# Will this change to a Trainium2 kernel pass its check?

The kernel runs 3 model parts in a row (mamba780, stable3, mt5d) on the 8 cores of one Trainium2 chip. It is written with Tile and Bass and kept as a source tree under src/, which a build step joins into one file. The check builds it, runs it in the instruction-level simulator with the race detector on, and compares the outputs with a reference. The source before the change passes.

## The change

~~~diff
--- a/src/common/consts.py
+++ b/src/common/consts.py
@@ -33,13 +33,9 @@
         nc.gpsimd.affine_select(out=self.halves[:], in_=self.halves[:], pattern=[[-1, 128]], compare_op=ALU.is_ge, fill=0.0, base=63, channel_multiplier=64)
 def late_consts(kit):
     nc, consts = kit.nc, kit.consts
-    consts.mask16 = kit.sbuf("mask16", [128, 16], F32)
-    nc.gpsimd.memset(consts.mask16[:], 1.0)
-    nc.gpsimd.affine_select(out=consts.mask16[:], in_=consts.mask16[:], pattern=[[-8, 16]], compare_op=ALU.is_ge, fill=0.0, base=0, channel_multiplier=1)
-    nc.gpsimd.affine_select(out=consts.mask16[:], in_=consts.mask16[:], pattern=[[8, 16]], compare_op=ALU.is_ge, fill=0.0, base=7, channel_multiplier=-1)
-    consts.fours = kit.sbuf("fours", [128, 4, 8], BF16)
-    own = consts.ident[:].rearrange("p (h g b) -> p h b g", h=4, b=4)
-    nc.gpsimd.tensor_tensor(out=consts.fours[:], in0=own[:, 0], in1=own[:, 1], op=ALU.add)
-    for h in (2, 3):
-        nc.gpsimd.tensor_tensor(out=consts.fours[:], in0=consts.fours[:], in1=own[:, h], op=ALU.add)
+    consts.spread = kit.sbuf("spread", [128, 4, 8, 4, 4], BF16)
+    nc.gpsimd.memset(consts.spread[:], 0.0)
+    own = consts.ident[:].rearrange("p (h g b) -> p g b h", h=4, b=4)
+    for b in range(4):
+        nc.gpsimd.tensor_copy(consts.spread[:, b, :, b, :], own[:, :, b, :])
 
--- a/src/common/plan.py
+++ b/src/common/plan.py
@@ -9,9 +9,8 @@
     "mask4": (2176, 32),
     "ones": (2208, 32),
     "minus_half": (2240, 32),
-    "mask16": (2272, 64),
-    "fours": (2336, 64),
-    "ones_row": (2400, 256),
-    "halves": (2656, 256),
+    "ones_row": (2272, 256),
+    "halves": (2528, 256),
+    "spread": (2784, 1024),
 }
 
--- a/src/mamba780/intake.py
+++ b/src/mamba780/intake.py
@@ -7,15 +7,14 @@
 def load(kit):
     nc, ins, m = kit.nc, kit.ins, {}
     rows = lambda name: ins["mamba780_" + name][:, :].rearrange("(p k) n -> p k n", k=KD)
-    pid = nc.scalar.partition_id()
     m["x"] = kit.stream.fetch("m.x", [128, D], ins["mamba780_x"][:, :], BF16)
+    pid = kit.pid = nc.sync.partition_id()
+    m["w_pg"] = kit.stream.fetch("m.w_pg", [128, KD, 256], rows("w_u")[:, :, 3072:], BF16)
+    m["w_val"] = kit.stream.fetch("m.w_val", [128, KD, MINE], rows("w_u")[:, :, ds(pid * MINE, MINE)], BF16)
+    m["taps_rows"] = kit.sbuf("m.taps", [TAPS, 640], BF16)
+    taps = ins["mamba780_taps"]
+    kit.stream.load(m["taps_rows"], (m["taps_rows"][:, :MINE], taps[:, ds(pid * MINE, MINE)]), (m["taps_rows"][:, MINE:], taps[:, 3072:]))
     m["w_z"] = kit.stream.fetch("m.w_z", [128, KD, MINE], rows("w_z"), BF16)
-    m["w_pg"] = kit.stream.fetch("m.w_pg", [128, KD, 256], rows("w_u")[:, :, 3072:], BF16)
-    m["taps_rows"] = kit.sbuf("m.taps", [TAPS, 640], BF16)
-    nc.scalar.dma_start(out=m["taps_rows"][:, :MINE], in_=ins["mamba780_taps"][:, ds(pid * MINE, MINE)])
-    nc.scalar.dma_start(out=m["taps_rows"][:, MINE:], in_=ins["mamba780_taps"][:, 3072:])
-    m["w_val"] = kit.sbuf("m.w_val", [128, KD, MINE], BF16)
-    nc.scalar.dma_start(out=m["w_val"][:], in_=rows("w_u")[:, :, ds(pid * MINE, MINE)])
     m["g_a"] = small(kit, "g_a", KD, 0, BF16)
     nc.scalar.dma_start(out=m["g_a"][:], in_=ins["mamba780_g_a"][:].rearrange("(p k) -> p k", k=KD))
     m["w_dt"] = kit.sbuf("m.w_dt", [128, KD, H], BF16)
@@ -30,7 +29,6 @@
     return m
 def load_out(kit, m):
     m["w_o"] = kit.stream.fetch("m.w_o", [128, 24, OUT], kit.ins["mamba780_w_o"][:, :].rearrange("(k p) n -> p k n", p=128), BF16)
-    kit.pid = kit.nc.sync.partition_id()
     m["xres"] = kit.stream.fetch("m.xres", [128, OUT], kit.ins["mamba780_x"][:, ds(kit.pid * OUT, OUT)], BF16)
 def steps_row(kit, m):
     nc = kit.nc
--- a/src/schedule.py
+++ b/src/schedule.py
@@ -27,9 +27,7 @@
     project.gated(kit, m)
     decay.fades(kit, m)
     project.channels(kit, m, project.VALUES, 3)
-    loads.pieces(kit, s, "k", 0, 8)
-    for name in "qkv":
-        loads.projection(kit, s, name)
+    loads.pieces(kit, s, "k", 0, 2)
     intake.scalars(kit, m)
     decay.links(kit, m)
     project.tapped(kit, m, project.VALUES, 3)
@@ -37,35 +35,38 @@
     mix.mixed(kit, m)
     out.gather_mix(kit, m)
     late_consts(kit)
-    keys.units(kit, s, 0, 6, banks=WIDE)
     qkv.window(kit, s, 1)
-    keys.units(kit, s, 6, 12, banks=WIDE)
     qkv.window(kit, s, 2)
-    keys.units(kit, s, 12, 16, banks=WIDE)
-    out.output(kit, m)
+    keys.units(kit, s, 0, 8, banks=WIDE)
+    step = out.output(kit, m)
+    kit.stream.hold(step)
+    loads.pieces(kit, s, "k", 2, 8)
+    for name in "qkv":
+        loads.projection(kit, s, name)
     out.gather_y(kit, m, y0)
     norm.scalars(kit, s)
     mt5d_loads.gain_columns(kit, d)
-    keys.units(kit, s, 16, 32, banks=WIDE)
+    keys.units(kit, s, 8, 24, banks=WIDE)
 def stable3(kit, s, d, y0):
     norm.normed(kit, s, y0)
     loads.pieces(kit, s, "k", 8, 12)
     norm.residual(kit, s, y0)
     qkv.project(kit, s, "q")
     qkv.turned(kit, s, "q")
+    keys.units(kit, s, 24, 28, "s")
     qkv.project(kit, s, "k")
     qkv.queries(kit, s)
     qkv.turned(kit, s, "k")
+    keys.units(kit, s, 28, 32, "s")
     qkv.project(kit, s, "v")
     qkv.fresh(kit, s)
-    loads.pieces(kit, s, "v", 0, 8)
+    loads.pieces(kit, s, "v", 0, 4)
     attention(kit, s, d, y0)
     warm_bank(kit, 4, 14)
     step = stable_out.output(kit, s, 0)
     gather(kit, stable_out.send_y(kit, s, 0))
     kit.stream.hold(step)
     mt5d_loads.heads(kit, d, "q", "k", "v")
-    loads.out_weights(kit, s, 1)
     stable_out.output(kit, s, 1)
     warm_bank(kit, 4, 8)
 def attention(kit, s, d, y0):
@@ -73,24 +74,25 @@
         s[name] = {}
     s["mixT"] = kit.sbuf("s.mixT", [80, 4, 96], BF16)
     scores.scores(kit, s, 0)
-    keys.units(kit, s, 32, 36, banks=(0, 1, 6, 7))
+    keys.units(kit, s, 32, 40, "s")
     scores.softmax(kit, s, 0)
+    mt5d_loads.memory(kit, d)
+    mt5d_loads.heads(kit, d, "ck", "cv")
+    loads.pieces(kit, s, "v", 4, 8)
     scores.scores(kit, s, 1)
-    keys.units(kit, s, 36, 42, banks=(0, 1, 6, 7))
     values.spread(kit, s, 0)
     scores.softmax(kit, s, 1)
-    keys.units(kit, s, 42, 48, banks=(0, 1, 6, 7))
-    mt5d_loads.memory(kit, d)
-    mt5d_loads.heads(kit, d, "ck", "cv")
+    keys.units(kit, s, 40, 48, "s")
     loads.pieces(kit, s, "v", 8, 12)
     loads.out_weights(kit, s, 0)
+    loads.out_weights(kit, s, 1)
     values.spread(kit, s, 1)
     scores.scores(kit, s, 2)
     scores.softmax(kit, s, 2)
+    values.summed(kit, s, 0)
+    values.spread(kit, s, 2)
     memory.transposed(kit, d)
-    values.summed(kit, s, 0)
     memory.keys(kit, d, 0)
-    values.spread(kit, s, 2)
     memory.keys(kit, d, 1)
     values.summed(kit, s, 1)
     for r in range(5):
--- a/src/stable3/plan.py
+++ b/src/stable3/plan.py
@@ -28,7 +28,9 @@
     "s.turn": (_A + 8288, 768),
     "s.raw": (_A + 9056, 512),
     "s.p": (_A + 9568, 1024),
-    **{f"s.diag{i}": (CONST + 2912 + 256 * i, 256) for i in range(3)},
+    "s.diag0": (CONST + 3808, 256),
+    "s.diag1": (ACTS + 17472, 256),
+    "s.diag2": (ACTS + 23840, 256),
     "s.o": (_A + 10848, 160),
     "s.mixT": (_A + 11008, 768),
     "s.res": (_A + 11776, 640),
--- a/src/stable3/scores.py
+++ b/src/stable3/scores.py
@@ -29,10 +29,13 @@
     nc.vector.reciprocal(total, total)
     p = s["P"][i] = kit.sbuf("s.p", [128, STEPS, H, CHUNKS], BF16)
     for h in range(H):
-        nc.vector.tensor_scalar(
+        nc.gpsimd.tensor_scalar(
             out=p[:, :, h, :], in0=raw[:].rearrange("p (j c) -> p j c", j=STEPS), scalar1=total, scalar2=kit.consts.mask4[:, h : h + 1], op0=ALU.mult, op1=ALU.mult
         )
     nc.vector.tensor_tensor(out=fresh, in0=fresh, in1=total, op=ALU.mult)
-    s["pn"][i] = fresh
+    dg = s["dg"][i] = kit.sbuf(f"s.diag{i}", [128, 4, 2, 4, H], BF16)
+    for c in range(4):
+        own = kit.consts.ident[:].rearrange("p (h q c b) -> p c q b h", h=H, q=2, c=4)[:, c]
+        nc.gpsimd.tensor_scalar(out=dg[:, c], in0=own, scalar1=fresh, scalar2=None, op0=ALU.mult)
     nc.vector.memset(s["win"][i][:E, :128, 0], 0.0)
 
--- a/src/stable3/values.py
+++ b/src/stable3/values.py
@@ -1,25 +1,24 @@
-from src.common.types import ALU, BF16
-from src.stable3.config import CHUNKS, EACH, GROUPS, PER, STEPS, E, H
+from src.common.types import BF16
+from src.stable3.config import EACH, GROUPS, PER, STEPS, E, H
 def spread(kit, s, i):
     nc = kit.nc
-    wide = kit.bank(5, f"spread_ps{i}", [128, STEPS, GROUPS])
-    for j in range(STEPS):
-        for b in range(4):
-            weights = s["P"][i][:, j, :, :].rearrange("p h c -> p (h c)")
-            nc.tensor.matmul(wide[32 * b : 32 * b + 32, j, :], lhsT=weights, rhs=kit.consts.fours[:, b, :], start=True, stop=True)
     slots = s["win"][i][:].rearrange("p n w -> p (n w)")
-    for q in range(2):
-        out = slots[:, 2048 * q : 2048 * q + 2048].rearrange("p (c j w) -> p c j w", c=4, j=STEPS)[:, :, :, 16 * q : 16 * q + 16]
-        part = wide[:, :, 4 * q : 4 * q + 4].rearrange("p j c -> p c j").unsqueeze(3).to_broadcast([128, 4, STEPS, 16])
-        mask = kit.consts.mask16[:].unsqueeze(1).unsqueeze(1).to_broadcast([128, 4, STEPS, 16])
-        nc.vector.tensor_tensor(out=out, in0=part, in1=mask, op=ALU.mult)
-    s["dg"][i] = kit.sbuf(f"s.diag{i}", [128, 4, 2, 4, H], BF16)
-    for c in range(4):
-        own = kit.consts.ident[:].rearrange("p (h q c b) -> p c q b h", h=H, q=2, c=4)[:, c]
-        nc.vector.tensor_scalar(out=s["dg"][i][:, c], in0=own, scalar1=s["pn"][i], scalar2=None, op0=ALU.mult)
+    for quarter in range(4):
+        wide = kit.bank(quarter % 2, f"spread_ps{i}{quarter}", [128, 4, 128])
+        steps = range(4 * quarter, 4 * quarter + 4)
+        for j in steps:
+            for b in range(4):
+                weights = s["P"][i][:, j, :, :].rearrange("p h c -> p (h c)")
+                pick = kit.consts.spread[:, b].rearrange("p g b h -> p (g b h)")
+                nc.tensor.matmul(wide[32 * b : 32 * b + 32, j - steps[0], :], lhsT=weights, rhs=pick, start=True, stop=True)
+        for q in range(2):
+            out = slots[:, 2048 * q : 2048 * q + 2048].rearrange("p (c j w) -> p c j w", c=4, j=STEPS)
+            out = out[:, :, steps[0] : steps[0] + 4, 16 * q : 16 * q + 16]
+            part = wide[:, :, 64 * q : 64 * q + 64].rearrange("p j (c n) -> p c j n", c=4)
+            (nc.scalar.copy if quarter % 2 else nc.vector.tensor_copy)(out, part)
 def summed(kit, s, i):
     nc = kit.nc
-    out = kit.bank(i % 2, f"o_ps{i}", [128, E])
+    out = kit.bank(5, f"o_ps{i}", [128, E])
     win = s["win"][i][:].rearrange("p n w -> p (n w)")
     nc.tensor.matmul(out[:], lhsT=s["dg"][i][:].rearrange("p c q b h -> p (c q b h)"), rhs=s["vn"][:, i, :], start=True, stop=False)
     for two in range(0, GROUPS, EACH):
@@ -33,7 +32,7 @@
                 )
     o = kit.sbuf("s.o", [128, E], BF16)
     nc.vector.tensor_copy(o[:], out[:])
-    flat = kit.bank(i % 2, f"o_t{i}", [E, 1, 128], BF16)
+    flat = kit.bank(4, f"o_t{i}", [E, 1, 128], BF16)
     nc.tensor.transpose(flat[:, 0, :], o[:], kit.consts.ident[:])
     mine = s["mixT"][:, :, PER * i : PER * i + PER].rearrange("e h (q c b) -> e c q b h", q=2, c=4)
     rows = flat[:, 0, :].rearrange("e (c q b h) -> e c q b h", c=4, q=2, b=4)
~~~

## Review

The diff moves s.diag0, s.diag1 and s.diag2 to new addresses and adds a constant of 1024 bytes. Which tiles of src/stable3/plan.py lie near the new addresses?

~~~text
$ cat -n src/stable3/plan.py | sed -n '1,60p'
1	from src.common.plan import ACTS, CONST, KT0, KT1, KT2, V0, V1, V2, WIN
2	PIECE = 5120
3	_A = ACTS + 6880
4	SBUF = {
5	    "s.kT0": (KT0, 32768),
6	    "s.kT1": (KT1, 32768),
7	    "s.kT2": (KT2, 32768),
8	    "s.w_q": (KT2, 12800),
9	    "s.w_k": (KT2 + 12800, 12800),
10	    "s.xn": (KT2 + 25600, 3072),
11	    "s.hT": (KT2 + 28672, 3840),
12	    **{f"s.k{i}": (KT1 + 12288 + PIECE * i, PIECE) for i in range(4)},
13	    **{f"s.k{4 + i}": (V0 + PIECE * i, PIECE) for i in range(4)},
14	    **{f"s.k{8 + i}": (V2 + PIECE * i, PIECE) for i in range(4)},
15	    "s.w_v": (V1, 12800),
16	    **{f"s.win{i}": (WIN + 8256 * i, 8256) for i in range(3)},
17	    **{f"s.v{4 * i + q}": (at + PIECE * q, PIECE) for i, at in enumerate((V0, V1, V2)) for q in range(4)},
18	    "s.w_next": (KT0, 6144),
19	    "s.w_rest": (KT0 + 6144, 14336),
20	    "s.all": (ACTS, 6144),
21	    "s.y0": (_A, 5120),
22	    "s.every1": (V2, 3584),
23	    "s.q": (_A + 5120, 640),
24	    "s.k": (_A + 5760, 640),
25	    "s.v": (_A + 6400, 640),
26	    "s.knT": (_A + 7040, 768),
27	    "s.vn": (_A + 7808, 480),
28	    "s.turn": (_A + 8288, 768),
29	    "s.raw": (_A + 9056, 512),
30	    "s.p": (_A + 9568, 1024),
31	    **{f"s.diag{i}": (CONST + 2912 + 256 * i, 256) for i in range(3)},
32	    "s.o": (_A + 10848, 160),
33	    "s.mixT": (_A + 11008, 768),
34	    "s.res": (_A + 11776, 640),
35	    "s.y0_": (_A + 12416, 192),
36	    "s.y1_": (_A + 12608, 448),
37	    "s.every0": (_A + 13056, 1536),
38	    "s.rows": (_A + 14592, 1024),
39	    "s.turn_row": (_A + 15616, 64),
40	    "s.small": (_A + 15680, 768),
41	}
~~~

In src/stable3/plan.py s.p ends at _A + 10592, which is ACTS + 17472, where s.diag1 starts; s.diag1 ends at _A + 10848, the start of s.o. s.small ends at _A + 16448, before s.diag2 at _A + 16960. Line 1 imports the regions from common/plan.py: what are their bases and sizes?

~~~text
$ cat -n src/common/plan.py | sed -n '1,40p'
1	CONST, KT0, KT1, KT2 = 0, 4096, 36864, 69632
2	WIN, V0, V1, V2, ACTS, END = 102400, 127168, 147648, 168128, 188608, 212800
3	SBUF = {
4	    "ident": (0, 256),
5	    "ident32": (256, 512),
6	    "upper": (768, 512),
7	    "late": (1280, 512),
8	    "causal": (1792, 384),
9	    "mask4": (2176, 32),
10	    "ones": (2208, 32),
11	    "minus_half": (2240, 32),
12	    "mask16": (2272, 64),
13	    "fours": (2336, 64),
14	    "ones_row": (2400, 256),
15	    "halves": (2656, 256),
16	}
~~~

CONST spans 0 to 4096, so spread (2784 to 3808) and s.diag0 (3808 to 4064) fit; ACTS spans 24192 bytes, so s.diag2 (23840 to 24096) fits. From these region names: which other plan lines place tiles in CONST or ACTS, where spread and the diag tiles now lie?

~~~text
$ grep -rnE 'ACTS|CONST|"m\.[a-z_0-9]+": \(|"d\.[a-z_0-9{}]+": \(|_A |_B ' src
src/stable3/plan.py:1:from src.common.plan import ACTS, CONST, KT0, KT1, KT2, V0, V1, V2, WIN
src/stable3/plan.py:3:_A = ACTS + 6880
src/stable3/plan.py:20:    "s.all": (ACTS, 6144),
src/stable3/plan.py:23:    "s.q": (_A + 5120, 640),
src/stable3/plan.py:24:    "s.k": (_A + 5760, 640),
src/stable3/plan.py:25:    "s.v": (_A + 6400, 640),
src/stable3/plan.py:26:    "s.knT": (_A + 7040, 768),
src/stable3/plan.py:27:    "s.vn": (_A + 7808, 480),
src/stable3/plan.py:28:    "s.turn": (_A + 8288, 768),
src/stable3/plan.py:29:    "s.raw": (_A + 9056, 512),
src/stable3/plan.py:30:    "s.p": (_A + 9568, 1024),
src/stable3/plan.py:31:    **{f"s.diag{i}": (CONST + 2912 + 256 * i, 256) for i in range(3)},
src/stable3/plan.py:32:    "s.o": (_A + 10848, 160),
src/stable3/plan.py:33:    "s.mixT": (_A + 11008, 768),
src/stable3/plan.py:34:    "s.res": (_A + 11776, 640),
src/stable3/plan.py:35:    "s.y0_": (_A + 12416, 192),
src/stable3/plan.py:36:    "s.y1_": (_A + 12608, 448),
src/stable3/plan.py:37:    "s.every0": (_A + 13056, 1536),
src/stable3/plan.py:38:    "s.rows": (_A + 14592, 1024),
src/stable3/plan.py:39:    "s.turn_row": (_A + 15616, 64),
src/stable3/plan.py:40:    "s.small": (_A + 15680, 768),
src/mamba780/plan.py:1:from src.common.plan import ACTS, KT0, KT1, V2
src/mamba780/plan.py:2:_B = KT1 + 9216
src/mamba780/plan.py:4:    "m.w_pg": (KT0, 6144),
src/mamba780/plan.py:5:    "m.w_val": (KT0 + 6144, 9216),
src/mamba780/plan.py:6:    "m.w_z": (KT0 + 15360, 9216),
src/mamba780/plan.py:7:    "m.diags": (KT0 + 24576, 5120),
src/mamba780/plan.py:8:    "m.tanh": (KT0 + 29696, 1536),
src/mamba780/plan.py:9:    "m.tanh2": (KT0 + 31232, 1536),
src/mamba780/plan.py:10:    "m.u2": (KT1, 1280),
src/mamba780/plan.py:11:    "m.gate2": (KT1 + 1280, 1536),
src/mamba780/plan.py:12:    "m.vdt": (KT1 + 2816, 768),
src/mamba780/plan.py:13:    "m.w_dt": (KT1 + 3584, 160),
src/mamba780/plan.py:14:    "m.taps": (KT1 + 3744, 1280),
src/mamba780/plan.py:15:    "m.u": (KT1 + 5024, 1312),
src/mamba780/plan.py:16:    "m.skips": (KT1 + 6336, 768),
src/mamba780/plan.py:17:    "m.g_rows": (KT1 + 7104, 256),
src/mamba780/plan.py:18:    "m.row": (KT1 + 7360, 32),
src/mamba780/plan.py:19:    "m.skip": (KT1 + 7392, 32),
src/mamba780/plan.py:20:    "m.x": (_B, 3072),
(82 lines in all)
~~~

The listing of 40 out of 82 lines shows no mt5d lines, so the question stays partly open. Stable3 has s.all at ACTS to ACTS + 6144. The diff loads mt5d heads and memory in src/schedule.py; where does src/mt5d/plan.py place its tiles?

~~~text
$ cat -n src/mt5d/plan.py | sed -n '1,60p'
1	from src.common.plan import ACTS, CONST, KT0, KT1, KT2, V0, WIN
2	_A = ACTS + 23328
3	SBUF = {
4	    "d.mem": (KT0 + 20480, 7680),
5	    "d.memT": (KT1, 7680),
6	    "d.w_ck": (KT0 + 28160, 2304),
7	    "d.w_cv": (KT0 + 30464, 2304),
8	    "d.kmT": (KT1 + 7680, 3840),
9	    "d.vm": (KT1 + 27648, 1920),
10	    "d.w_q": (KT1 + 12288, 2304),
11	    "d.w_k": (KT1 + 14592, 2304),
12	    "d.w_v": (KT1 + 16896, 2304),
13	    "d.w_cq": (KT1 + 19200, 2304),
14	    "d.w_gu": (KT1 + 21504, 6144),
15	    "d.w_o": (KT2, 12288),
16	    "d.w_co": (KT2 + 12288, 12288),
17	    "d.w_down": (V0, 3072),
18	    "d.down": (V0 + 3072, 192),
19	    "d.downs": (V0 + 3264, 1536),
20	        "d.xn": (WIN + 3072, 1536),
21	    "d.hT": (WIN + 4608, 1152),
22	    "d.qT": (WIN + 5760, 576),
23	    "d.kT": (WIN + 6336, 576),
24	    "d.v": (WIN + 6912, 384),
25	    "d.s": (WIN + 7296, 1152),
26	    "d.p": (WIN + 8448, 3840),
27	    "d.pT": (WIN + 12288, 2880),
28	    "d.mixT": (WIN + 15168, 384),
29	    "d.hid": (WIN + 15552, 384),
30	    "d.y": (WIN + 15936, 1536),
31	    **{f"d.g{i}": (WIN + 17472 + 768 * i, 768) for i in range(4)},
32	    "d.junk": (WIN + 20544, 768),
33	    "d.R": (WIN + 21312, 384),
34	    "d.all": (ACTS, 3072),
35	    "d.all2": (ACTS + 3072, 3072),
36	    "d.small": (_A, 512),
37	    "d.gain_rows": (ACTS + 19936, 1536),
38	}
~~~

The diff's largest hunks are in src/schedule.py, which orders loads, key units, scores and the mt5d memory. In what order do the unchanged lines stand around these hunks?

~~~text
$ cat -n src/schedule.py | sed -n '1,80p'
1	from src.common.consts import late_consts
2	from src.common.exchange import gather
3	from src.common.matmul import warm_bank
4	from src.common.types import BF16, ORDERED
5	from src.mamba780 import decay, intake, mix, out, project
6	from src.mt5d import cross, ffn, loads as mt5d_loads, memory, selfattn, stream
7	from src.stable3 import keys, loads, norm, out as stable_out, qkv, scores, values
8	WIDE = (4, 5, 6, 7)
9	def start(kit, m):
10	    m.update(intake.load(kit))
11	    intake.load_out(kit, m)
12	def mamba780(kit, m, s, d, y0):
13	    qkv.window(kit, s, 0)
14	    warm_bank(kit, 2, 12)
15	    intake.normed(kit, m)
16	    loads.vectors(kit, s)
17	    mt5d_loads.gains(kit, d)
18	    warm_bank(kit, 6, 4)
19	    intake.steps_row(kit, m)
20	    project.steps(kit, m)
21	    decay.steps(kit, m)
22	    project.channels(kit, m, project.LINKS, 2)
23	    intake.taps(kit, m)
24	    project.gates(kit, m)
25	    project.tapped(kit, m, project.LINKS, 2)
26	    decay.decays(kit, m)
27	    project.gated(kit, m)
28	    decay.fades(kit, m)
29	    project.channels(kit, m, project.VALUES, 3)
30	    loads.pieces(kit, s, "k", 0, 8)
31	    for name in "qkv":
32	        loads.projection(kit, s, name)
33	    intake.scalars(kit, m)
34	    decay.links(kit, m)
35	    project.tapped(kit, m, project.VALUES, 3)
36	    decay.values(kit, m)
37	    mix.mixed(kit, m)
38	    out.gather_mix(kit, m)
39	    late_consts(kit)
40	    keys.units(kit, s, 0, 6, banks=WIDE)
41	    qkv.window(kit, s, 1)
42	    keys.units(kit, s, 6, 12, banks=WIDE)
43	    qkv.window(kit, s, 2)
44	    keys.units(kit, s, 12, 16, banks=WIDE)
45	    out.output(kit, m)
46	    out.gather_y(kit, m, y0)
47	    norm.scalars(kit, s)
48	    mt5d_loads.gain_columns(kit, d)
49	    keys.units(kit, s, 16, 32, banks=WIDE)
50	def stable3(kit, s, d, y0):
51	    norm.normed(kit, s, y0)
52	    loads.pieces(kit, s, "k", 8, 12)
53	    norm.residual(kit, s, y0)
54	    qkv.project(kit, s, "q")
55	    qkv.turned(kit, s, "q")
56	    qkv.project(kit, s, "k")
57	    qkv.queries(kit, s)
58	    qkv.turned(kit, s, "k")
59	    qkv.project(kit, s, "v")
60	    qkv.fresh(kit, s)
61	    loads.pieces(kit, s, "v", 0, 8)
62	    attention(kit, s, d, y0)
63	    warm_bank(kit, 4, 14)
64	    step = stable_out.output(kit, s, 0)
65	    gather(kit, stable_out.send_y(kit, s, 0))
66	    kit.stream.hold(step)
67	    mt5d_loads.heads(kit, d, "q", "k", "v")
68	    loads.out_weights(kit, s, 1)
69	    stable_out.output(kit, s, 1)
70	    warm_bank(kit, 4, 8)
71	def attention(kit, s, d, y0):
72	    for name in ("S", "G", "P", "pn", "dg"):
73	        s[name] = {}
74	    s["mixT"] = kit.sbuf("s.mixT", [80, 4, 96], BF16)
75	    scores.scores(kit, s, 0)
76	    keys.units(kit, s, 32, 36, banks=(0, 1, 6, 7))
77	    scores.softmax(kit, s, 0)
78	    scores.scores(kit, s, 1)
79	    keys.units(kit, s, 36, 42, banks=(0, 1, 6, 7))
80	    values.spread(kit, s, 0)
~~~

Plan of mt5d: d.small spans ACTS + 23328 to 23840 and ends where s.diag2 starts; d.gain_rows ends at ACTS + 21472; d.mem lies in KT0 from 20480, shared with s.kT0. Schedule line 66 and the hunks use kit.stream.hold, and the hunks change bank numbers; where is hold defined?

~~~text
$ grep -rnE 'def (hold|load|fetch|bank|sbuf|units|output|loads|pieces|gather)|kit\.bank\(|\.hold\(|mask16|fours|"pn"|partition_id|pid' src
src/stable3/norm.py:9:    flat = kit.bank(5, "affine_t", [128, RUN, 2 * KD // RUN], BF16)
src/stable3/norm.py:14:    turn = kit.bank(4, "turn_ps", [128, 2, TURN])
src/stable3/norm.py:19:    nc, pid = kit.nc, kit.nc.gpsimd.partition_id()
src/stable3/norm.py:22:    nc.gpsimd.dma_start(out=s["res"][:, :NEXT], in_=y0[ROWS:, ds(pid * NEXT, NEXT)])
src/stable3/norm.py:23:    nc.gpsimd.dma_start(out=s["res"][:, NEXT:], in_=y0[ROWS:, ds(pid * REST + 8 * NEXT, REST)])
src/stable3/norm.py:39:        flat = kit.bank(third, f"s_x_t{third}", [128, RUN, 128], BF16)
src/stable3/values.py:5:    wide = kit.bank(5, f"spread_ps{i}", [128, STEPS, GROUPS])
src/stable3/values.py:9:            nc.tensor.matmul(wide[32 * b : 32 * b + 32, j, :], lhsT=weights, rhs=kit.consts.fours[:, b, :], start=True, stop=True)
src/stable3/values.py:14:        mask = kit.consts.mask16[:].unsqueeze(1).unsqueeze(1).to_broadcast([128, 4, STEPS, 16])
src/stable3/values.py:19:        nc.vector.tensor_scalar(out=s["dg"][i][:, c], in0=own, scalar1=s["pn"][i], scalar2=None, op0=ALU.mult)
src/stable3/values.py:22:    out = kit.bank(i % 2, f"o_ps{i}", [128, E])
src/stable3/values.py:36:    flat = kit.bank(i % 2, f"o_t{i}", [E, 1, 128], BF16)
src/stable3/scores.py:6:    out = s["S"][i] = kit.bank(2 + i % 2, f"s_ps{i}", [128, STEPS, CHUNKS])
src/stable3/scores.py:14:    gram = s["G"][i] = kit.bank(4, f"gram_ps{i}", [128, 128])
src/stable3/scores.py:36:    s["pn"][i] = fresh
src/stable3/loads.py:17:def pieces(kit, s, name, first, last):
src/stable3/loads.py:23:    s["w_" + name] = kit.stream.fetch("s.w_" + name, [E, 32, cols], w[:, :, ds(kit.pid * cols + at, cols)], BF16)
src/stable3/qkv.py:8:    ps = s["ps"][name] = kit.bank(2 + "qkv".index(name), f"{name}_ps", [B, H, E])
src/stable3/qkv.py:22:    qT = kit.bank(0, "q_t", [E, H, B], BF16)
src/stable3/qkv.py:30:    kT = kit.bank(1, "kn_t", [E, H, B], BF16)
src/stable3/qkv.py:35:    vn = kit.bank(5, "vn_ps", [128, BLOCKS, E])
src/stable3/out.py:5:def gather_mix(kit, s):
src/stable3/out.py:8:def output(kit, s, part):
src/stable3/out.py:11:    ps = kit.bank(2 + part, f"y1_ps{part}", [B, width])
src/stable3/keys.py:11:    flat = kit.bank(bank, f"k_t{n}", [E, 8, 128], BF16)
src/stable3/keys.py:16:def units(kit, s, first, last, engines="vsvsv", banks=(6, 7)):
src/mamba780/mix.py:5:    out = kit.bank(1, "mix_ps", [128, 3, 128])
src/mamba780/mix.py:15:    total = kit.bank(0, "ss_ps", [128, 1])
src/mamba780/intake.py:7:def load(kit):
src/mamba780/intake.py:10:    pid = nc.scalar.partition_id()
src/mamba780/intake.py:15:    nc.scalar.dma_start(out=m["taps_rows"][:, :MINE], in_=ins["mamba780_taps"][:, ds(pid * MINE, MINE)])
src/mamba780/intake.py:18:    nc.scalar.dma_start(out=m["w_val"][:], in_=rows("w_u")[:, :, ds(pid * MINE, MINE)])
src/mamba780/intake.py:31:def load_out(kit, m):
src/mamba780/intake.py:33:    kit.pid = kit.nc.sync.partition_id()
src/mamba780/intake.py:34:    m["xres"] = kit.stream.fetch("m.xres", [128, OUT], kit.ins["mamba780_x"][:, ds(kit.pid * OUT, OUT)], BF16)
src/mamba780/intake.py:37:    wide = kit.bank(5, "row_ps", [128, 2 * H])
src/mamba780/intake.py:46:    flat = kit.bank(4, "taps_t", [128, 5, TAPS], BF16)
src/mamba780/intake.py:57:    flat = kit.bank(5, "gain_t", [128, 1, 4], BF16)
src/mamba780/intake.py:61:    wide = kit.bank(4, "skip_ps", [128, 3])
src/mamba780/intake.py:79:        flat = kit.bank(half, f"x_t{half}", [128, 6, 128], BF16)
(92 lines in all)
~~~

The listing gave src/stable3/keys.py line 16 for units and src/mamba780/intake.py for the pid, but its 40 of 92 lines left out hold and the definitions in common. The diff binds step to out.output and calls hold: where is stream defined?

~~~text
$ grep -rnE 'def (hold|load|fetch|bank|sbuf|place|issue|gather|copy)\(|hold|return |wait_ge|add_dep|class ' src
src/main.py:9:    return {**mamba.SHARDS, **stable.SHARDS, **mt5d.SHARDS}
src/stable3/norm.py:6:    return kit.sbuf("s.small", [128, width], dtype, part=at)
src/stable3/norm.py:50:    return step
src/stable3/out.py:15:    return last
src/stable3/out.py:18:    return s[f"every{part}"][:], s[f"y{part}"][:], "R p c -> S p R c"
src/mamba780/intake.py:6:    return kit.sbuf("m.small", [128, width], dtype, part=at)
src/mamba780/intake.py:7:def load(kit):
src/mamba780/intake.py:30:    return m
src/mamba780/out.py:19:    return step
src/schedule.py:66:    kit.stream.hold(step)
src/schedule.py:103:    kit.stream.hold(d["hT_done"])
src/schedule.py:120:    kit.stream.hold(step)
src/common/kit.py:4:class Kit:
src/common/kit.py:10:    def sbuf(self, name, shape, dtype, part=0):
src/common/kit.py:11:        return self.arena.sbuf(name, shape, dtype, part)
src/common/kit.py:12:    def bank(self, number, name, shape, *dtype):
src/common/kit.py:13:        return self.arena.bank(number, name, shape, *dtype)
src/common/arena.py:5:class Arena:
src/common/arena.py:15:    def sbuf(self, name, shape, dtype, part=0):
src/common/arena.py:19:        return self.bytes.tile(list(shape), dtype, name=name.replace(".", "_"), offset=at + part)
src/common/arena.py:20:    def bank(self, number, name, shape, dtype=F32):
src/common/arena.py:22:        return self.banks.tile(list(shape), dtype, name=name, offset=number * BANK)
src/common/stream.py:3:class Stream:
src/common/stream.py:9:    def hold(self, step):
src/common/stream.py:11:    def load(self, tile, *pieces):
src/common/stream.py:20:        return tile
src/common/stream.py:21:    def fetch(self, name, shape, in_, dtype):
src/common/stream.py:23:        return self.load(tile, (tile[:], in_))
src/common/consts.py:3:class Consts:
src/common/matmul.py:6:    return begun
src/common/matmul.py:11:    return step
src/common/exchange.py:2:def gather(kit, *sends):
src/mt5d/stream.py:7:    return kit.sbuf("d.small", [128, width], dtype, part=at)
src/mt5d/stream.py:13:    return [d["x"][:, i, :] for i in range(2)]
src/mt5d/stream.py:41:    return x[:]
src/mt5d/stream.py:43:    return slice(64 * (h % 2), 64 * (h % 2) + 64), h // 2
src/mt5d/stream.py:48:    return ps
src/mt5d/stream.py:71:    return step
src/build.py:20:    return SRC.parent / (module.replace(".", "/") + ".py")
src/build.py:40:    return out
(49 lines in all)
~~~

The listing places hold, load and fetch in src/common/stream.py lines 9 to 23, and src/mamba780/out.py line 19 returns a step, likely that of output. The diff holds the stream earlier and sends taps through load: which engine issues its DMAs, and what do hold and load chain them to?

~~~text
$ cat -n src/common/stream.py | sed -n '1,24p'
1	from src.common.order import after
2	RING = 10
3	class Stream:
4	    def __init__(self, kit):
5	        self.kit = kit
6	        self.ring = [kit.tc.alloc_semaphore(f"stream{i}") for i in range(RING)]
7	        self.started = 0
8	        self.held_by = None
9	    def hold(self, step):
10	        self.held_by = step
11	    def load(self, tile, *pieces):
12	        sem = self.ring[self.started % RING]
13	        self.started += 1
14	        with self.kit.tc.tile_critical(name=f"load{self.started}", done={(sem, 16 * len(pieces)): [tile[:]]}) as section:
15	            if self.held_by is not None:
16	                after(self.kit, section, self.held_by.ins, "the stream pauses for an exchange")
17	                self.held_by = None
18	            for out, in_ in pieces:
19	                self.kit.nc.sync.dma_start(out=out, in_=in_).then_inc(sem, 16)
20	        return tile
21	    def fetch(self, name, shape, in_, dtype):
22	        tile = self.kit.sbuf(name, shape, dtype)
23	        return self.load(tile, (tile[:], in_))
~~~

Stream issues each load on nc.sync, matching the sync pid, with ten semaphores reused in rotation and 16 increments per piece; hold ties the section of the next load to the given step and is then cleared. The new two-piece taps load and reordered loads shift the rotation: how does tile_critical treat done thresholds when a semaphore is reused?

~~~text
$ grep -rnE 'done=|done:|done\b.*(semaphore|sem)|semaphore.*(reuse|race)|different increments' docs
(library or docs, not printed)
~~~

The Tile guide, 02-tile.md lines 140 to 160, says done values count from a section's entry and sections may share a semaphore; reuse in flight remains to weigh. d.small is cut by part, and s.diag2 starts at its end: do its parts stay below 512?

~~~text
$ grep -rnE 'small\(|part: |d\.gain_rows|gain_rows|"d\.(mem|w_ck|w_cv|small)"|assert .*(part|at)|_bank\(|kit\.bank\(|psum\(' src/mt5d
src/mt5d/selfattn.py:13:    v_ps = d["v_ps"] = kit.bank(3, "d_v", [T, MINE])
src/mt5d/selfattn.py:20:    s_ps = d["s_ps"] = kit.bank(4, "d_s", [T, H, T])
src/mt5d/selfattn.py:26:    top, total = small(kit, "top", H, 160)[:T, :], small(kit, "total", H, 192)[:T, :]
src/mt5d/selfattn.py:39:    flat = kit.bank(5, "d_p_t", [T, H, T], BF16)
src/mt5d/selfattn.py:43:    out = kit.bank(1, "d_mix", [128, 2, T])
src/mt5d/cross.py:10:    s = d["cs"][h] = kit.bank(2 + 2 * (h % 2), f"d_cs{h}", [T, SRC])
src/mt5d/cross.py:15:    var = d["var"][h] = small(kit, f"cross{h}", 4, 224 + 32 * h)[:T, :]
src/mt5d/cross.py:26:    flat = kit.bank(0, f"d_cp_t{h}", [128, RT, 128], BF16)
src/mt5d/cross.py:34:    d["rs8"] = small(kit, "rs8", 1, 320)[:T, :]
src/mt5d/cross.py:42:    d["cmix"] = kit.bank(1, "d_cmix", [128, 2, T])
src/mt5d/stream.py:6:def small(kit, name, width, at, dtype=F32):
src/mt5d/stream.py:7:    return kit.sbuf("d.small", [128, width], dtype, part=at)
src/mt5d/stream.py:9:    d["x"] = kit.bank(6, "d_stream", [T, 2, 512])[:, :, :HALF]
src/mt5d/stream.py:17:    flat = kit.bank(0, "d_x_t", [128, KD, 128], BF16)
src/mt5d/stream.py:25:    ms, rs = small(kit, "ms", 2, 96)[:T, :], small(kit, "rs", 1, 128)[:T, :]
src/mt5d/stream.py:33:    ps = kit.bank(5, "d_roots", [128, T])
src/mt5d/stream.py:45:    ps = kit.bank(bank, f"across{bank}", [128, 2, width])
src/mt5d/plan.py:4:    "d.mem": (KT0 + 20480, 7680),
src/mt5d/plan.py:6:    "d.w_ck": (KT0 + 28160, 2304),
src/mt5d/plan.py:7:    "d.w_cv": (KT0 + 30464, 2304),
src/mt5d/plan.py:36:    "d.small": (_A, 512),
src/mt5d/plan.py:37:    "d.gain_rows": (ACTS + 19936, 1536),
src/mt5d/memory.py:9:        flat = kit.bank(6 + k % 2, f"mem_t{k}", [128, RT, 128], BF16)
src/mt5d/memory.py:16:    ps = kit.bank(6, f"km_ps{half}", [128, 2, 512])
src/mt5d/memory.py:23:    ps = kit.bank(6 + r % 2, f"vm_ps{r}", [128, MINE])
src/mt5d/ffn.py:8:    ps = d["gu"] = kit.bank(1, "d_gu", [128, 4, T])
src/mt5d/ffn.py:25:    ps = kit.bank(1, "d_down", [T, OUT])
src/mt5d/loads.py:6:    d["gain_rows"] = kit.sbuf("d.gain_rows", [3, D], BF16)
src/mt5d/loads.py:8:        kit.nc.gpsimd.dma_start(out=d["gain_rows"][i : i + 1, :], in_=kit.ins["mt5d_" + name][:].rearrange("(one n) -> one n", one=1))
src/mt5d/loads.py:10:    flat = kit.bank(4, "gains_t", [128, KD, 4], BF16)
src/mt5d/loads.py:11:    cols = d["gain_rows"][:].rearrange("g (p k) -> g k p", k=KD)
src/mt5d/loads.py:13:    columns = kit.sbuf("d.small", [128, 3, KD], BF16)
src/mt5d/loads.py:18:    d["mem"] = kit.stream.fetch("d.mem", [128, RT, D], kit.ins["mt5d_mem"][:, :].rearrange("(r p) c -> p r c", p=128), BF16)
~~~

The printed d.small parts start at 320 or below, with sizes still inside 512, and s.diag2 starts behind them. memory uses banks 6 and 7, not bank 5 or 4. The diff moves the probability and diagonal writes to gpsimd: where do raw, fresh and total lie in src/stable3/scores.py, and when does softmax first use the window?

~~~text
$ cat -n src/stable3/scores.py | sed -n '1,40p'
1	from src.common.types import ACT, ALU, AXIS, BF16, F32
2	from src.stable3.config import CHUNKS, PER, SCALE, STEPS, E, H
3	from src.stable3.norm import small
4	def scores(kit, s, i):
5	    nc = kit.nc
6	    out = s["S"][i] = kit.bank(2 + i % 2, f"s_ps{i}", [128, STEPS, CHUNKS])
7	    win = s["win"][i][:E].rearrange("e n w -> e (n w)")
8	    for b in range(PER):
9	        for h in range(H):
10	            at = 32 * (PER * h + b) - b
11	            lane = 32 * (b % 4) + CHUNKS * h
12	            keys = s["kT"][i][:, b // 4, :, lane : lane + CHUNKS]
13	            nc.tensor.matmul(out[32 * h : 32 * h + 32, :, :], lhsT=win[:, at : at + 32], rhs=keys, start=b == 0, stop=b == PER - 1)
14	    gram = s["G"][i] = kit.bank(4, f"gram_ps{i}", [128, 128])
15	    nc.tensor.matmul(gram[:], lhsT=s["win"][i][:E, :128, 0], rhs=s["knT"][:, i, :, :].rearrange("e h b -> e (h b)"), start=True, stop=True)
16	def softmax(kit, s, i):
17	    nc = kit.nc
18	    var = small(kit, f"soft{i}", 8, 448 + 32 * i)
19	    new, top, shift, total, fresh = (var[:, j : j + 1] for j in range(5))
20	    flat = s["S"][i][:].rearrange("p j c -> p (j c)")
21	    raw = kit.sbuf("s.raw", [128, STEPS * CHUNKS], F32)
22	    nc.vector.scalar_tensor_tensor(out=raw[:], in0=s["G"][i][:], scalar=1.0, in1=kit.consts.ident32[:], op0=ALU.mult, op1=ALU.mult, accum_out=new)
23	    nc.vector.tensor_reduce(out=top, in_=flat, axis=AXIS.X, op=ALU.max)
24	    nc.vector.tensor_tensor(out=top, in0=top, in1=new, op=ALU.max)
25	    nc.vector.tensor_single_scalar(out=shift, in_=top, scalar=-SCALE, op=ALU.mult)
26	    nc.scalar.activation(out=raw[:], in_=flat, func=ACT.Exp, scale=SCALE, bias=shift, accum_out=total)
27	    nc.scalar.activation(out=fresh, in_=new, func=ACT.Exp, scale=SCALE, bias=shift)
28	    nc.vector.tensor_tensor(out=total, in0=total, in1=fresh, op=ALU.add)
29	    nc.vector.reciprocal(total, total)
30	    p = s["P"][i] = kit.sbuf("s.p", [128, STEPS, H, CHUNKS], BF16)
31	    for h in range(H):
32	        nc.vector.tensor_scalar(
33	            out=p[:, :, h, :], in0=raw[:].rearrange("p (j c) -> p j c", j=STEPS), scalar1=total, scalar2=kit.consts.mask4[:, h : h + 1], op0=ALU.mult, op1=ALU.mult
34	        )
35	    nc.vector.tensor_tensor(out=fresh, in0=fresh, in1=total, op=ALU.mult)
36	    s["pn"][i] = fresh
37	    nc.vector.memset(s["win"][i][:E, :128, 0], 0.0)
~~~

In src/stable3/scores.py raw is the SBUF tile s.raw (line 21), total and fresh are columns of s.small (lines 18 to 19), and line 37 clears the window after the gram read of line 15. The diff passes "s" to keys.units: how does src/stable3/keys.py use engines, and how do units consume pieces and allocate kT tiles?

~~~text
$ cat -n src/stable3/keys.py | sed -n '1,40p'
1	from src.common.matmul import transposes, warm
2	from src.common.types import BF16, F32
3	from src.stable3.config import EACH, GROUPS, STEPS, E
4	def unit(kit, s, n, engine, bank):
5	    nc = kit.nc
6	    group, half = n // 2, n % 2
7	    block = group // GROUPS
8	    if n % (2 * GROUPS) == 0:
9	        s["kT"][block] = kit.sbuf(f"s.kT{block}", [E, GROUPS, STEPS, 128], BF16)
10	    raw = s["raw_k"][group // EACH][:, group % EACH, :]
11	    flat = kit.bank(bank, f"k_t{n}", [E, 8, 128], BF16)
12	    warm(kit, flat[:, :2, :].bitcast(F32))
13	    transposes(kit, flat[:, :, :], [raw[:, E * j : E * j + E] for j in range(8 * half, 8 * half + 8)], kit.consts.ident)
14	    out = s["kT"][block][:, group % GROUPS, 8 * half : 8 * half + 8, :]
15	    (nc.vector.tensor_copy if engine == "v" else nc.scalar.copy)(out, flat[:])
16	def units(kit, s, first, last, engines="vsvsv", banks=(6, 7)):
17	    for n in range(first, last):
18	        unit(kit, s, n, engines[n % len(engines)], banks[n % len(banks)])
~~~

src/stable3/keys.py lines 16 to 18 index engines modulo the length, so "s" is valid and selects scalar.copy. Line 9 allocates kT1 at unit 16 and kT2 at unit 32 if GROUPS is 8, as the plan's counts suggest. The internals of tile_critical, the whole of mamba780/out.py and the schedule after line 80 were not read. Does the changed kernel pass the check?

## Verdict

1. The change reorders loads and key units, moves work to gpsimd and scalar, replaces mask16 and fours by spread, and moves the diag tiles.
2. Memory: spread is 2784-3808 and s.diag0 3808-4064, below KT0 at 4096. s.diag1 fills the gap between s.p and s.o (stable3/plan.py 30, 32). s.diag2 is ACTS+23840 to 24096, after d.small (mt5d/plan.py 36) and below the end at 24192.
3. Pieces: k0-k3 share KT1 with s.kT1, allocated at unit 16 (keys.py 8-9, likely with GROUPS 8), after their likely last use in unit 15. v0-v3 replace k4-k7 after unit 31, v4-v7 replace w_v, and v8-v11 replace k8-k11 after unit 47. d.mem takes KT0 bytes after scores 0. Trace order closes these.
4. Values: the mask4 factor in softmax leaves one head per row, so spread's head columns give the block diagonal that mask16 gave. Window clearing (scores.py 37) still precedes spread.
5. Banks: 0, 1, 4 and 5 are taken after their earlier readers in trace order; memory uses 6 and 7.
6. The sync pid matches stream.py 19. Hold follows a step whose inputs were loaded earlier, so a cycle is unlikely.
7. Weightiest, open: reuse of the ten stream semaphores (stream.py 12, 14). Counts start at section entry and Tile likely orders reuse. The kernel most likely passes.

Forecast: passes.

## The check

~~~text
tile_stack_mamba780_stable3_mt5d.py: 37 modules, 1249 lines
Relative error of output 0 in the simulator: 3.911e-03
Relative error of output 1 in the simulator: 4.921e-03
Relative error of output 2 in the simulator: 7.563e-03
1 passed
~~~

## What the pass rests on

The changed kernel passed, with relative errors of 3.911e-03, 4.921e-03 and 7.563e-03. The moved s.diag0 address beside the new spread constant is the buffer choice to test. From kit.py lines 10 to 13: does src/common/arena.py release or check an older tile whose bytes a new tile takes?

~~~text
$ cat -n src/common/arena.py | sed -n '1,30p'
1	from math import prod
2	from src.common.types import F32, PSUM, SIZE
3	BANK = 2048
4	SBUF_BYTES = 212_800
5	class Arena:
6	    def __init__(self, tc, stack, *plans):
7	        self.plan = {}
8	        for plan in plans:
9	            for name, (at, size) in plan.items():
10	                assert name not in self.plan, name
11	                assert at % 32 == 0 and at + size <= SBUF_BYTES, (name, at, size)
12	                self.plan[name] = (at, size)
13	        self.bytes = stack.enter_context(tc.tile_pool(name="arena", bufs=1))
14	        self.banks = stack.enter_context(tc.tile_pool(name="banks", bufs=1, space=PSUM))
15	    def sbuf(self, name, shape, dtype, part=0):
16	        at, size = self.plan[name]
17	        need = prod(shape[1:]) * SIZE[dtype]
18	        assert part + need <= size, (name, part, need, size)
19	        return self.bytes.tile(list(shape), dtype, name=name.replace(".", "_"), offset=at + part)
20	    def bank(self, number, name, shape, dtype=F32):
21	        assert prod(shape[1:]) * SIZE[dtype] <= BANK * (8 - number), (name, shape)
22	        return self.banks.tile(list(shape), dtype, name=name, offset=number * BANK)
~~~

The tile call with an offset is in src/common/arena.py, as the earlier listing showed at line 19. What does the Tile guide say of tiles placed by offset that overlap?

~~~text
$ grep -rnE 'offset=|overlap.*(tile|slot)|potentially conflicting|released.*(tile|read)' docs/trainium-docs/programming-models/02-tile.md
(library or docs, not printed)
~~~

Arena.sbuf checks sizes only within one planned tile, and passes the planned address plus part as offset. Line 48 of 02-tile.md says that tiles with offsets may overlap, and that the first write of such a tile is made to wait for the last use of older tiles whose bytes it takes. Does the same section, to line 66, say what happens when that last use is traced later?

~~~text
$ cat -n docs/trainium-docs/programming-models/02-tile.md | sed -n '46,70p'
(library or docs, not printed)
~~~

Line 48 has a first write wait for the last use of the earlier tile, and line 62 names a related stop of the compile; the section does not say what an ordinary later-traced use does. The diff's s.diag0 starts exactly at the end of spread. Does the build still find an order when s.diag0 lies on the last 256 bytes of spread?

The placement of s.diag0 at CONST + 3808 keeps it behind spread, which occupies 2784 to 3808. At CONST + 3552 it takes the last 256 bytes of spread. softmax(0) writes s.diag0 on gpsimd, yet values.spread reads spread for blocks 0, 1 and 2 afterwards. The first write of s.diag0 must wait for the last use of spread, while the spread of block 1 needs s.p from softmax(1), a later gpsimd write. The scheduler should find this cycle and refuse the kernel at the build with a deadlock about a tile slot.

~~~diff
--- a/src/stable3/plan.py
+++ b/src/stable3/plan.py
@@ -28,7 +28,7 @@
     "s.turn": (_A + 8288, 768),
     "s.raw": (_A + 9056, 512),
     "s.p": (_A + 9568, 1024),
-    "s.diag0": (CONST + 3808, 256),
+    "s.diag0": (CONST + 3552, 256),
     "s.diag1": (ACTS + 17472, 256),
     "s.diag2": (ACTS + 23840, 256),
     "s.o": (_A + 10848, 160),
~~~

A deadlock at the build is likely: Tile's scheduler should report that the first write of s_diag0 waits for the release of spread, whose later reads stand behind it. No core of the simulator should run.

~~~text
tile_stack_mamba780_stable3_mt5d.py: 37 modules, 1249 lines
E   concourse.bass_interp.DeadlockException: Deadlock detected!
E   Tile s_diag0_1435 (needed by I-1436, InstTensorScalarPtr from src/stable3/scores.py:39) is waiting for a slot of tag 'offset=3552 bytes=256 bufs=1 align_bytes=32' of pool 'arena' (bufs=1); live tiles on the bytes of that tag's free slots: spread_523.
E   If tiles on the same bytes must be live at the same time, give one of them other bytes, for example with offset= or a larger ring window.
Core 0 deadlocked waiting for tile slot s_diag0_1435 (space=SB, bytes=32768, tag=Some("offset=3552 bytes=256 bufs=1 align_bytes=32_arena_95")) in I-1436
(cores stuck: [0]; every core's waits and its program are in check.log)
1 failed
~~~

## Why

The changed kernel passed. In src/common/plan.py the new constant spread takes bytes 2784 to 3808; src/stable3/plan.py puts s.diag0 right behind it, at 3808 to 4064, below KT0 at 4096. In the trace, softmax of block 0 writes s.diag0 on gpsimd before the matmuls of values.spread read spread for blocks 0, 1 and 2. With s.diag0 moved to 3552, on the last 256 bytes of spread, the build deadlocked: s_diag0, needed at src/stable3/scores.py line 39, waited for a slot on whose bytes spread_523 was live. That run bears out this one placement; the runs do not isolate the moved loads, key units, banks, hold or stream semaphores. In these runs, s.diag0 held on bytes apart from the constants that values.spread still had to read, and failed on bytes of such a constant.

Read before the verdict: src/stable3/plan.py:1-60, src/common/plan.py:1-40, src/mt5d/plan.py:1-60, src/schedule.py:1-80, src/common/stream.py:1-24, src/stable3/scores.py:1-40, src/stable3/keys.py:1-40.
